# Will this change to a Trainium2 kernel pass its check?

The kernel runs 3 model parts in a row (internlm, longf, tinymoe) on the 8 cores of one Trainium2 chip. It is written with Tile and Bass and kept as a source tree under src/, which a build step joins into one file. The check builds it, runs it in the instruction-level simulator with the race detector on, and compares the outputs with a reference. The source before the change passes.

## The change

~~~diff
--- a/src/common/exchange.py
+++ b/src/common/exchange.py
@@ -9,18 +9,13 @@
         self.used += 1
         got = self.handle.remote_dma_broadcast_einops(out, src, remote_sem=sem, **pattern)
         self.handle.wait_inc(sem, got, acquire=[out])
-    def to_first(self, whole, landing, src):
+    def to_first(self, wholes, pairs):
         sem = self.handle.sems[self.used]
         self.used += 1
-        self.sent.append((sem, first.send(self.tc, self.handle, sem, landing, src), whole))
+        self.sent.append((sem, first.send(self.tc, self.handle, sem, pairs), wholes))
+        return self.sent[-1]
     def collect(self, store):
         first.collect(self.tc, self.handle, self.sent, store)
-    def gather_from(self, senders, out, src, pattern, landing):
-        sems = self.handle.sems[self.used : self.used + 2]
-        self.used += 2
-        got, gained = first.gather_from(self.tc, self.handle, senders, sems, out, src, pattern, landing)
-        self.handle.wait_inc(sems[0], got, acquire=[out[:, :senders]])
-        return sems[1], gained, out[:, senders:]
     def gather(self, out, src, pattern, **sizes):
         self._send(out, src, repeat=pattern, sizes=sizes)
     def scatter(self, out, src, pattern, **sizes):
--- a/src/common/first.py
+++ b/src/common/first.py
@@ -7,30 +7,25 @@
 def route(arm):
     phys = int(logical_to_physical_core_id(arm.logical - arm.logical % CORES, arm.node_id_4))
     return PhysicalAddress.from_phys(phys, node_id=arm.node_id_4), get_dma_mask_from_physical(arm.pa.phys, phys)
-def send(tc, handle, sem, landing, src):
-    gains = {}
+def send(tc, handle, sem, pairs):
+    gains = 0
     for rank, arm in arms(tc, ENGINE.Pool):
         if rank == 0:
-            handle.wait_entry_barrier(synchronizes=[landing(0)])
+            handle.wait_entry_barrier(synchronizes=[landing(0) for landing, _ in pairs])
             continue
         first, mask = route(arm)
-        handle.remote_dma(landing(rank), src, remote_sem=sem, pid=first.pnc, routing_id=first.rid, dma_engine_mask=mask)
-        gains[rank] = mask.bit_count()
-    return sum(gains.values())
-def gather_from(tc, handle, senders, sems, out, src, pattern, landing):
-    gains, got = 0, 0
-    for rank, arm in arms(tc, ENGINE.Pool):
-        if rank < senders:
-            got = handle.remote_dma_broadcast_einops(out, src, remote_sem=sems[0], repeat=pattern)
-        else:
-            first, mask = route(arm)
-            handle.remote_dma(landing(rank), src, remote_sem=sems[1], pid=first.pnc, routing_id=first.rid, dma_engine_mask=mask)
-            gains += mask.bit_count() if arm.logical < CORES else 0
-    return got * senders // CORES, gains
+        for landing, src in pairs:
+            handle.remote_dma(landing(rank), src, remote_sem=sem, pid=first.pnc, routing_id=first.rid, dma_engine_mask=mask)
+        gains += mask.bit_count() * len(pairs) if arm.logical < CORES else 0
+    return gains
+def on_first(tc, store):
+    for rank, _ in arms(tc, ENGINE.SP):
+        if rank == 0:
+            store()
 def collect(tc, handle, received, store):
     for rank, _ in arms(tc, ENGINE.Pool, ENGINE.SP, ENGINE.Activation):
         if rank == 0:
-            for sem, gain, landing in received:
-                handle.wait_inc(sem, gain, acquire=[landing])
+            for sem, gain, landings in received:
+                handle.wait_inc(sem, gain, acquire=landings)
             store()
 
--- a/src/common/program.py
+++ b/src/common/program.py
@@ -16,7 +16,7 @@
         self.turns = Banks(self.arena, [5, 4])
         self.mixes = Banks(self.arena, [5])
         self.heads = Banks(self.arena, [6, 7])
-        self.outputs = Banks(self.arena, [7])
+        self.outputs = Banks(self.arena, [7, 6])
         self.near = Banks(self.arena, [2, 3], width=2)
         self.scores = Banks(self.arena, [4, 5])
         self.sums = Banks(self.arena, [6, 7])
--- a/src/common/softmax.py
+++ b/src/common/softmax.py
@@ -1,13 +1,17 @@
 from src.common.types import ALU, FN, FREE
-def softmax(nc, weights, scores, scale, small):
-    low, bias, total, inverse = (small[:, n, :] for n in range(4))
+def exponents(nc, weights, scores, scale, small):
+    low, bias, total = (small[:, n, :] for n in range(3))
     for n, score in enumerate(scores):
         nc.vector.reduce_max(low[:, n : n + 1], score, axis=FREE, negate=True)
     nc.vector.tensor_single_scalar(bias, low, scale, ALU.mult)
     for n, score in enumerate(scores):
         one = slice(n, n + 1)
         nc.scalar.activation(weights[n], score, FN.Exp, bias=bias[:, one], scale=scale, accum_out=total[:, one])
-    nc.vector.reciprocal(inverse, total)
-    for n in range(len(scores)):
-        nc.vector.tensor_scalar_mul(weights[n], weights[n], inverse[:, n : n + 1])
+def normalize(nc, weights, small):
+    nc.vector.reciprocal(small[:, 3, :], small[:, 2, :])
+    for n, tile in enumerate(weights):
+        nc.vector.tensor_scalar_mul(tile, tile, small[:, 3, n : n + 1])
+def softmax(nc, weights, scores, scale, small):
+    exponents(nc, weights, scores, scale, small)
+    normalize(nc, weights, small)
 
--- a/src/internlm/attention.py
+++ b/src/internlm/attention.py
@@ -1,6 +1,6 @@
 from src.common.evac import copy
 from src.common.pe import chain, flip
-from src.common.softmax import softmax
+from src.common.softmax import exponents, normalize
 from src.common.types import BF16, F32, P
 from src.internlm.config import HEAD, QUERIES, SCALE, TILES
 BANK_TILES = 4
@@ -13,16 +13,22 @@
         k.nc.tensor.matmul(out[:, first:last, :], lhsT=query, rhs=keys[:, first:last, :], start=True, stop=last <= i)
     chain(k.nc, out[:, i, :], [(k.consts.ident[:], k.consts.upto[:])], start=False)
     return out
-def weigh(k, plan, i):
+def begin_weights(k, plan, i):
     scores = [score(k, plan, i, g)[:].rearrange("t j r -> t (j r)") for g in range(QUERIES)]
     tiles = plan.weighted[i] = [plan.weights.take() for _ in range(QUERIES)]
     flat = [t[:].rearrange("t j r -> t (j r)")[:, : (i + 1) * P] for t in tiles]
-    softmax(k.nc, flat, scores, SCALE, plan.small.take()[:])
+    plan.scored[i] = flat, plan.small.take()[:]
+    exponents(k.nc, flat, scores, SCALE, plan.scored[i][1])
+def end_weights(k, plan, i):
+    normalize(k.nc, *plan.scored[i])
+def weigh(k, plan, i):
+    begin_weights(k, plan, i)
+    end_weights(k, plan, i)
 def flip_weights(k, plan, i):
-    count, last = i + 1, i == TILES - 1
-    turned, turns = plan.weightsT.take(), k.pairs if last else k.turns
-    for g, engine in enumerate(("act" if last else "dve", "act")):
-        bank = turns.take("turn", [P, count, P], BF16)
+    count = i + 1
+    turned = plan.weightsT.take()
+    for g, engine in enumerate(("dve", "act")):
+        bank = k.turns.take("turn", [P, count, P], BF16)
         flip(k.nc, bank, [plan.weighted[i][g][:, j, :] for j in range(count)], k.consts.ident)
         copy(k.nc, engine, turned[:, :count, g, :], bank[:])
     plan.weighted[i] = turned
--- a/src/internlm/config.py
+++ b/src/internlm/config.py
@@ -11,6 +11,7 @@
 WEIGHTS = (("w_q", QUERIES * HEAD), ("w_k", HEAD), ("w_v", HEAD))
 CHUNKS = 2
 ANGLE_PARTS = (range(1), range(1, TILES))
-COLUMNS = 256
-READERS = 3
+READ = 768
+NEAR_COLUMNS = READ // 8
+FAR_COLUMNS = (WIDTH - READ) // 8
 
--- a/src/internlm/loads.py
+++ b/src/internlm/loads.py
@@ -1,6 +1,7 @@
 from src.common.stream import Load
 from src.common.types import P
 from src.internlm.config import ANGLE_PARTS, CHUNKS, QUERIES, STEPS, TILES, WEIGHTS
+from src.internlm.tokens import far_columns, near_columns
 def projection_loads(k, plan, c):
     size = STEPS // CHUNKS
     for (name, _), tile in zip(WEIGHTS, plan.w[c]):
@@ -21,7 +22,8 @@
     yield x[2]
     yield from angle_loads(k, plan, 1)
     yield from x[3:]
-def output_loads(k, plan):
-    src = k.ins["internlm_w_o"][:, :].rearrange("(r g p) n -> p r g n", g=QUERIES, p=P)
-    yield Load(plan.w_o, plan.w_o[:], src, "gpsimd")
+def output_loads(k, plan, core):
+    for tile, columns in ((plan.w_near, near_columns(core)), (plan.w_far, far_columns(core))):
+        src = k.ins["internlm_w_o"][:, columns].rearrange("(r g p) n -> p r g n", g=QUERIES, p=P)
+        yield Load(tile, tile[:], src, "gpsimd")
 
--- a/src/internlm/output.py
+++ b/src/internlm/output.py
@@ -1,19 +1,34 @@
-from src.common.first import collect
+from src.common.evac import copy
+from src.common.first import collect, on_first
 from src.common.pe import chain
-from src.common.types import ALU, CORES, F32, P
-from src.internlm.config import COLUMNS, QUERIES, READERS
-def project_out(k, link, plan, i):
-    out = k.outputs.take("proj", [P, COLUMNS], F32)
-    heads = [(r, g) for r in range(CORES) for g in range(QUERIES)]
-    chain(k.nc, out[:], [(plan.mix_all[i][:, r, g, :], plan.w_o[:, r, g, :]) for r, g in heads])
-    y = plan.y.take()
-    k.nc.vector.tensor_tensor(y[:], out[:], plan.x_own[:, i, :], ALU.add)
-    landing = lambda rank: plan.y_all[i][:, rank, :]
-    plan.landed[i] = link.gather_from(READERS, plan.y_all[i][:], y[:], "R t c -> S t R c", landing)
-def store_output(k, link, plan, tiles):
+from src.common.types import CORES, F32, P
+from src.internlm.config import QUERIES, READ
+def project_columns(k, plan, i, w, x):
+    out = k.outputs.take("proj", [P, x.shape[-1]], F32)
+    heads = [(plan.mix_all[i][:, r, g, :], w[:, r, g, :]) for r in range(CORES) for g in range(QUERIES)]
+    chain(k.nc, out[:], [(k.consts.ident[:], x), *heads])
+    return out
+def project_near(k, link, plan, i):
+    out, y = project_columns(k, plan, i, plan.w_near, plan.x_near[:, i, :]), plan.y.take()
+    copy(k.nc, "dve", y[:], out[:])
+    link.gather(plan.y_near[i][:], y[:], "R t c -> S t R c")
+def project_far(k, plan, i):
+    out = project_columns(k, plan, i, plan.w_far, plan.x_far[:, i, :])
+    copy(k.nc, "act", plan.y_far[i][:, 0, :], out[:])
+def send_far(link, plan, tiles):
+    def pair(i):
+        return lambda rank: plan.y_far[i][:, rank, :], plan.y_far[i][:, 0, :]
+    plan.landed[tiles] = link.to_first([plan.y_far[i][:, 1:, :] for i in tiles], [pair(i) for i in tiles])
+def store_near(k, plan, tiles):
     def store():
         for i in tiles:
-            rows = k.outs[0][i * P : (i + 1) * P, :]
-            k.nc.sync.dma_start(out=rows, in_=plan.y_all[i][:].rearrange("t r c -> t (r c)"))
-    collect(k.tc, link.handle, [plan.landed[i] for i in tiles], store)
+            rows = k.outs[0][i * P : (i + 1) * P, 0:READ]
+            k.nc.sync.dma_start(out=rows, in_=plan.y_near[i][:].rearrange("t r c -> t (r c)"))
+    on_first(k.tc, store)
+def store_far(k, link, plan, tiles):
+    def store():
+        for i in tiles:
+            rows = k.outs[0][i * P : (i + 1) * P, READ:]
+            k.nc.sync.dma_start(out=rows, in_=plan.y_far[i][:].rearrange("t r c -> t (r c)"))
+    collect(k.tc, link.handle, [plan.landed[tiles]], store)
 
--- a/src/internlm/plan.py
+++ b/src/internlm/plan.py
@@ -1,7 +1,7 @@
 from src.common.arena import A, B, C, D, Ring
 from src.common.memory import GATHERED, WORK, WORK_END, X_OWN, Y_ALL
 from src.common.types import BF16, CORES, F32, P
-from src.internlm.config import ANGLE_PARTS, CHUNKS, COLUMNS, HEAD, QUERIES, STEPS, TILES, TURNED, WEIGHTS, WIDTH
+from src.internlm.config import ANGLE_PARTS, CHUNKS, FAR_COLUMNS, HEAD, NEAR_COLUMNS, QUERIES, STEPS, TILES, TURNED, WEIGHTS, WIDTH
 ORDER = (1, 2, 3, 4, 0)
 class Plan:
     def __init__(self, k):
@@ -16,10 +16,16 @@
                 at += size * width * 2
         self.xT = Ring(a, "xT", [P, STEPS, P], BF16, D, 2, "attn1")
         self.mix_all = [a.sbuf("mix_all", [P, CORES, QUERIES, P], BF16, GATHERED + 4096 * i, "load-proj1") for i in tiles]
-        self.w_o = a.sbuf("w_o", [P, CORES, QUERIES, COLUMNS], BF16, D + 28_672, "load-proj1")
-        self.y = Ring(a, "y", [P, COLUMNS], BF16, B + 24_576, 3, "proj1-attn2")
-        self.x_own = a.sbuf("x_own", [P, TILES, COLUMNS], BF16, X_OWN, "load-proj1")
-        self.y_all = [a.sbuf("y_all", [P, CORES, COLUMNS], BF16, Y_ALL + 4096 * ORDER.index(i), "load-attn2") for i in tiles]
+        s = k.area(D + 28_672, D + 36_864)
+        self.w_near = s.take("w_near", [P, CORES, QUERIES, NEAR_COLUMNS], BF16, "load-proj1")
+        self.w_far = s.take("w_far", [P, CORES, QUERIES, FAR_COLUMNS], BF16, "load-proj1")
+        self.y = Ring(a, "y", [P, NEAR_COLUMNS], BF16, B + 24_576, 3, "proj1-attn2")
+        s = k.area(X_OWN, Y_ALL)
+        self.x_near = s.take("x_near", [P, TILES, NEAR_COLUMNS], BF16, "load-proj1")
+        self.x_far = s.take("x_far", [P, TILES, FAR_COLUMNS], BF16, "load-proj1")
+        at = [Y_ALL + 4096 * ORDER.index(i) for i in tiles]
+        self.y_near = [a.sbuf("y_near", [P, CORES, NEAR_COLUMNS], BF16, at[i], "load-attn2") for i in tiles]
+        self.y_far = [a.sbuf("y_far", [P, CORES, FAR_COLUMNS], BF16, at[i] + 1536, "load-attn2") for i in tiles]
         self.junk = Ring(a, "junk", [P, WIDTH], BF16, A + 24_576, 1, "load")
         self.gain_wide = a.sbuf("gain_wide", [P, STEPS], F32, A + 28_672, "load")
         s = k.area(WORK, WORK_END)
@@ -38,7 +44,7 @@
         self.weightsT = s.ring("weightsT", [P, TILES, QUERIES, P], BF16, 1, "attn1")
         self.small = s.ring("small", [P, 4, QUERIES], F32, 4, "attn1")
         self.mix = s.ring("mix", [P, QUERIES, P], BF16, 3, "attn1")
-        self.flipped, self.projected, self.heads, self.weighted, self.landed = {}, {}, {}, {}, {}
+        self.flipped, self.projected, self.heads, self.scored, self.weighted, self.landed = {}, {}, {}, {}, {}, {}
     def angles_of(self, i):
         part = next(n for n, tiles in enumerate(ANGLE_PARTS) if i in tiles)
         return [t[:, i - ANGLE_PARTS[part][0], :] for t in self.angles[part]]
--- a/src/internlm/tokens.py
+++ b/src/internlm/tokens.py
@@ -3,8 +3,12 @@
 from src.common.norms import inverse_root, mean_square
 from src.common.pe import flip
 from src.common.types import BF16, P
-from src.internlm.config import CHUNKS, COLUMNS, EPS, STEPS, WIDTH
+from src.internlm.config import CHUNKS, EPS, FAR_COLUMNS, NEAR_COLUMNS, READ, STEPS, WIDTH
 HALF = STEPS // 2
+def near_columns(core):
+    return bass.ds(core * NEAR_COLUMNS, NEAR_COLUMNS)
+def far_columns(core):
+    return bass.ds(core * FAR_COLUMNS + READ, FAR_COLUMNS)
 def fold_gain(k, plan, c):
     size = STEPS // CHUNKS
     if c == 0:
@@ -17,7 +21,8 @@
     one = slice(i, i + 1)
     mean_square(k.nc, plan.mean_square[:, one], plan.x[i][:], WIDTH, plan.junk.take()[:])
     inverse_root(k.nc, plan.root[:, one], plan.mean_square[:, one], EPS, k.consts.half[:])
-    k.nc.gpsimd.tensor_copy(plan.x_own[:, i, :], plan.x[i][:, bass.ds(core * COLUMNS, COLUMNS)])
+    k.nc.gpsimd.tensor_copy(plan.x_near[:, i, :], plan.x[i][:, near_columns(core)])
+    k.nc.gpsimd.tensor_copy(plan.x_far[:, i, :], plan.x[i][:, far_columns(core)])
 def flip_tokens(k, plan, i):
     xT = plan.flipped[i] = plan.xT.take()
     blocks = plan.x[i][:].rearrange("t (p s) -> t s p", s=STEPS)
--- a/src/longf/config.py
+++ b/src/longf/config.py
@@ -14,7 +14,6 @@
 EPS = 1e-5
 WINDOW = 128
 FIRST_TILE = 1
-SOURCE_CORES = 3
 NEAR = 96
 NEAR_TILES = 3
 NEAR_PARTS = (512, 256)
--- a/src/longf/own.py
+++ b/src/longf/own.py
@@ -43,7 +43,7 @@
         h, b = divmod(s, BLOCKS)
         k.nc.tensor.transpose(bank[h * OWN : (h + 1) * OWN, b, :], plan.total[:, s, :], k.consts.ident[:])
     norm(k, plan, plan.y, bank[:].rearrange("p b c -> p (b c)"), plan.mid, "m")
-    link.to_first(plan.midT_all[:], lambda rank: plan.midT_all[:, rank], plan.y[:].rearrange("p (s t) -> p s t", s=STEPS))
+    link.to_first([plan.midT_all[:]], [(lambda rank: plan.midT_all[:, rank], plan.y[:].rearrange("p (s t) -> p s t", s=STEPS))])
 def store_output(k, plan):
     rows = k.outs[1][:, :].rearrange("(r t) (h c) -> h t r c", t=OWN, h=2)
     for h in range(2):
--- a/src/longf/tokens.py
+++ b/src/longf/tokens.py
@@ -1,9 +1,9 @@
 from src.common.evac import copy
 from src.common.pe import cut, flip
 from src.common.types import BF16, P
-from src.longf.config import FIRST_TILE, SOURCE_CORES, STEPS, TILES
+from src.longf.config import FIRST_TILE, STEPS, TILES
 def rows_of(before, j):
-    return before.y_all[FIRST_TILE + j][:, 0:SOURCE_CORES, :].rearrange("t r c -> t (r c)")
+    return before.y_near[FIRST_TILE + j][:].rearrange("t r c -> t (r c)")
 def flip_tokens(k, plan, before, j):
     plan.flipped[j] = plan.xT_last if j == TILES - 1 else plan.xT.take()
     bank = k.flips.take("flip", [P, STEPS, P], BF16)
--- a/src/main.py
+++ b/src/main.py
@@ -2,7 +2,7 @@
 from src.schedule import run
 EIGHT = ("core_a", "core_b", "hbm")
 def input_shard_spec():
-    columns = ("internlm_w_q", "internlm_w_k", "internlm_w_v", "internlm_w_o", "longf_w_up", "tinymoe_gates")
+    columns = ("internlm_w_q", "internlm_w_k", "internlm_w_v", "longf_w_up", "tinymoe_gates")
     experts = ("tinymoe_w_gate", "tinymoe_w_up", "tinymoe_w_down")
     spec = {name: (None, EIGHT) for name in columns} | {name: (EIGHT, None, None) for name in experts}
     return spec | {"longf_b_up": (EIGHT,), "longf_w_down": (EIGHT, None)}
--- a/src/schedule.py
+++ b/src/schedule.py
@@ -26,7 +26,7 @@
 from src.tinymoe.pipeline import Pipeline
 from src.tinymoe.plan import Plan as Plan3
 QUARTER = STEPS1 // 4
-LATER_SENDS = 14
+LATER_SENDS = 13
 class Schedule:
     def __init__(self, k):
         self.k, self.core, self.pool_core = k, k.nc.sync.partition_id(), k.nc.gpsimd.partition_id()
@@ -45,11 +45,11 @@
         self.k.stream.load(loads, self.mark)
     def begin(self):
         self.load(loads1.first_loads(self.k, self.one))
-        self.connect([t[:] for t in self.one.mix_all[:-1] + self.one.y_all[1:-1]], 3 * TILES1 - 5, spare=LATER_SENDS)
+        self.connect([t[:] for t in self.one.mix_all[:-1] + self.one.y_near[1:-1]], 2 * TILES1 - 3, spare=LATER_SENDS)
     def internlm(self):
         k, p = self.k, self.one
         return {
-            "load_w_o": lambda: self.load(loads1.output_loads(k, p)),
+            "load_w_o": lambda: self.load(loads1.output_loads(k, p, self.pool_core)),
             "stats": lambda i: tokens1.statistics(k, p, i, self.pool_core),
             "flip": lambda i: tokens1.flip_tokens(k, p, i),
             "fold": lambda c: tokens1.fold_gain(k, p, c),
@@ -57,16 +57,22 @@
             "turn": lambda i: qkv1.turn_heads(k, p, i),
             "flip_heads": lambda i: qkv1.flip_heads(k, p, i),
             "weigh": lambda i: attention1.weigh(k, p, i),
+            "begin_weights": lambda i: attention1.begin_weights(k, p, i),
+            "end_weights": lambda i: attention1.end_weights(k, p, i),
             "flip_weights": lambda i: attention1.flip_weights(k, p, i),
             "mix": lambda i: attention1.mix_values(k, self.link, p, i),
-            "output": lambda i: output1.project_out(k, self.link, p, i),
-            "store": lambda *tiles: output1.store_output(k, self.link, p, tiles),
+            "near_out": lambda i: output1.project_near(k, self.link, p, i),
+            "far_out": lambda i: output1.project_far(k, p, i),
+            "send_far": lambda *tiles: output1.send_far(self.link, p, tiles),
+            "store_near": lambda *tiles: output1.store_near(k, p, tiles),
+            "store_far": lambda *tiles: output1.store_far(k, self.link, p, tiles),
         }
     def longf(self):
         k, p = self.k, self.two
         def near_links():
-            last = (self.one.mix_all[-1], self.one.y_all[-1], self.one.y_all[0])
-            self.connect([t[:] for t in (p.near_mix_all, p.near_parts, p.near_sum, *last)], 8, "near")
+            one = self.one
+            arrivals = (p.near_mix_all, p.near_parts, p.near_sum, one.mix_all[-1], one.y_near[-1], one.y_near[0], *one.y_far)
+            self.connect([t[:] for t in arrivals], 7, "near")
         def last_links():
             arrivals = (p.mix_all, p.midT_all, p.parts, self.three.parts, self.three.y_all)
             self.connect([t[:] for t in arrivals], 6, "last")
--- a/src/score.py
+++ b/src/score.py
@@ -15,8 +15,13 @@
 weigh = step("weigh")
 flip_weights = step("flip_weights")
 mix = step("mix")
-output = step("output")
-store = step("store")
+begin_weights = step("begin_weights")
+end_weights = step("end_weights")
+near_out = step("near_out")
+far_out = step("far_out")
+send_far = step("send_far")
+store_near = step("store_near")
+store_far = step("store_far")
 late_consts = step("late_consts")
 near_consts = step("near_consts")
 flip2 = step("flip2")
@@ -49,33 +54,33 @@
 load_lift = step("load_lift")
 load_lower = step("load_lower")
 INTERNLM = (
-    stats(0), flip(0), stats(1), fold(0), fold(1), load_w_o(), load_biases(), load_rows(), load_lift(0),
+    stats(0), flip(0), stats(1), fold(0), fold(1), load_w_o(), load_biases(), load_rows(), load_lift(0, 0),
     project(0, 0), project(0, 1), flip(1), project(0, 2), project(0, 3), turn(0), stats(2), load_heads(),
     project(1, 0), project(1, 1), flip(2), project(1, 2), flip_heads(0), weigh(0), project(1, 3), turn(1), stats(3),
     project(2, 0), project(2, 1), flip_heads(1), flip_weights(0), flip(3), weigh(1), mix(0), project(2, 2), project(2, 3),
-    turn(2), late_consts(),
+    turn(2), stats(4), late_consts(),
     project(3, 0), flip_heads(2), flip_weights(1), project(3, 1), mix(1), weigh(2), flip(4), project(3, 2), project(3, 3),
     turn(3), flip_weights(2), project(4, 0), flip_heads(3), mix(2), weigh(3), project(4, 1), project(4, 2), project(4, 3),
-    flip_weights(3), mix(3), stats(4), output(1), output(2), turn(4), output(3),
+    flip_weights(3), turn(4), mix(3), flip_heads(4), begin_weights(4), near_out(1), near_out(2), end_weights(4), near_out(3),
 )
 CROSSING = (
-    links(0), flip2(0), flip2(1), flip_heads(4), weigh(4), project2(0), project2(1), flip_heads2(0), flip_heads2(1),
-    near_consts(),
+    links(0), near_consts(), flip2(0), project2(0), flip2(1), flip_heads2(0), project2(1), flip_weights(4), flip2(2), mark(1),
+    load_lift(0, 1, after=1), store_near(1, 2, 3), flip_heads2(1), project2(2), mix(4), flip_heads2(2),
 )
 LONGF = (
-    flip2(2), mark(1), load_lift(1, 0, after=1), store(1, 2, 3), project2(2), flip_heads2(2),
-    near_attend(0), flip_weights(4), near_attend(1), mix(4), near(0), near_attend(2), near_attend(3),
-    output(4), spread_norm(0), spread_norm(1), weigh2(0), output(0),
-    near(1), mark(2), load_lift(1, 1, after=2), load_lower(0, after=2), near(2), project2(3), near(3), near(4), near(5), near(6),
-    flip_heads2(3), weigh2(1), load_step_biases(), load_small(), flip_weights2(0), mix2(0),
-    near(7), links(1), spread_norm(2), spread_norm(3), weigh2(2), flip_weights2(1), mix2(1), load_own(),
-    near(8), load_lift(2, after=3), load_lower(1, after=3), store(4, 0), warm(2),
+    near_attend(0), near_attend(1), near(0), far_out(1), near_attend(2), near_attend(3),
+    near_out(4), spread_norm(0), spread_norm(1), weigh2(0), weigh2(1),
+    near(1), mark(2), load_lift(1, after=2), near(2), project2(3), far_out(2), far_out(3), near(3), near(4), near(5), near(6),
+    flip_heads2(3), weigh2(2), flip_weights2(0), mix2(0), flip_weights2(1), mix2(1), spread_norm(2), spread_norm(3),
+    far_out(4), far_out(0), near_out(0), load_step_biases(), load_small(),
+    near(7), send_far(0, 1, 2, 3, 4), links(1), weigh2(3), flip_weights2(2), mix2(2), load_own(),
+    near(8), load_lift(2, after=3), load_lower(0, after=3), load_lower(1, after=3), store_near(4, 0),
+    store_far(0, 1, 2, 3, 4), flip_weights2(3), mix2(3), own(0),
 )
 TINYMOE = (
-    tokens3(0), tokens3(1), lift(0, 0), flip_weights2(2), weigh2(3), lift(0, 1), mix2(2), tokens3(2), lift(0, 2),
-    flip_weights2(3), lift(0, 3), mix2(3), own(0), gate(0), load_lift(3), lift(1, 0, 1, 2, 3), gate(1), load_lift(4),
-    load_lower(2), lower(0), load_lower(3), own(1), expert(2), load_lower(4), own(2), expert(3), expert(4),
+    tokens3(0), tokens3(1), lift(0, 0), lift(0, 1), tokens3(2), lift(0, 2), lift(0, 3), gate(0), load_lift(3), own(1),
+    lift(1), gate(1), own(2), lower(0), load_lower(2), load_lift(4), expert(2), load_lower(3), load_lower(4),
     own_lift(0), own_lift(1), own_lift(2), own_lower(0), own_lower(1), own_lower(2), own_lower(3), own_lower(4),
-    own_lower(5), own(3), lower(4), finish(0), own(4), finish(1), finish(2),
+    own_lower(5), own(3), expert(3), expert(4), own(4), lower(4), finish(0), finish(1), finish(2),
 )
 
--- a/src/tinymoe/output.py
+++ b/src/tinymoe/output.py
@@ -14,7 +14,7 @@
 def finish(k, link, plan):
     with k.nc.allow_low_precision(reason="sum of eight in f32, rounded once to the output type"):
         k.nc.vector.tensor_reduce(plan.total[:], plan.parts[:].rearrange("t r c -> t c r"), FREE, ALU.add)
-    link.to_first(plan.y_all[:], lambda rank: plan.y_all[:, rank, :], plan.total[:])
+    link.to_first([plan.y_all[:]], [(lambda rank: plan.y_all[:, rank, :], plan.total[:])])
 def store(k, plan):
     columns = k.outs[2][:, :].rearrange("t (r c) -> t r c", r=CORES)
     k.nc.sync.dma_start(out=columns[:, 0, :], in_=plan.total[:])
--- a/src/tinymoe/plan.py
+++ b/src/tinymoe/plan.py
@@ -18,20 +18,19 @@
             self.gate.append(a.sbuf("gate", [P, STEPS, HIDDEN], BF16, lift, lift_life))
             self.up.append(a.sbuf("up", [P, STEPS, HIDDEN], BF16, lift + MATRIX, lift_life))
             self.down.append(a.sbuf("down", [P, HIDDEN_STEPS, WIDTH], BF16, lower, lower_life))
-        s = k.area(Y_ALL, Y_ALL + 12_288)
+        s = k.area(WORK + 2048, WORK_END - 1760)
+        self.junk = a.sbuf("junk3", [TOKENS, SOURCE_WIDTH], BF16, s.at, "ffn2")
+        self.gated = s.ring("gated", [P, HIDDEN_STEPS, TOKENS], F32, 2, "moe-moe2")
+        self.lifted = s.ring("lifted", [P, HIDDEN_STEPS, TOKENS], F32, 2, "moe-moe2")
         self.hT = s.take("hT", [P, STEPS, TOKENS], BF16, "moe-moe2")
         self.root = s.take("root3", [P, TOKENS], F32, "moe-moe2")
         self.factor = s.take("factor", [P, EXPERTS, TOKENS], F32, "moe-moe2")
-        self.gated = s.ring("gated", [P, HIDDEN_STEPS, TOKENS], F32, 2, "moe-moe2")
-        self.lifted = s.ring("lifted", [P, HIDDEN_STEPS, TOKENS], F32, 2, "moe-moe2")
-        self.hidden = s.ring("hidden3", [P, HIDDEN_STEPS, TOKENS], BF16, 2, "moe-moe2")
-        s = k.area(WORK + 13_824, WORK_END - 1760)
         self.mean_square = s.take("mean_square3", [TOKENS, 1], F32, "moe")
         self.scale = s.take("scale3", [TOKENS, 1], F32, "moe")
         self.high = s.take("high", [TOKENS, 1], BF16, "moe")
         self.low = s.take("low", [TOKENS, 1], F32, "moe")
         self.scales = s.take("scales", [TOKENS, 2, TOKENS], BF16, "moe")
-        self.junk = a.sbuf("junk3", [TOKENS, SOURCE_WIDTH], BF16, D, "moe")
+        self.hidden = k.area(D, D + 1536).ring("hidden3", [P, HIDDEN_STEPS, TOKENS], BF16, 2, "moe-moe2")
         s = k.area(Y_ALL - 256, Y_ALL)
         self.gain = s.take("gain3", [P, STEPS // 2, 2], BF16, "attn2-moe2")
         self.gates = s.take("gates", [TOKENS, EXPERTS], BF16, "attn2-moe2")
~~~

## Review

The change splits the InternLM output into near and far columns, moves memory and reorders the score. How does schedule.py connect the exchanges, gate the order and run the steps?

~~~text
$ cat -n src/schedule.py | sed -n '1,80p'
1	from contextlib import ExitStack
2	from src import score
3	from src.common.exchange import exchange
4	from src.common.pe import keep_warm
5	from src.common.program import Program
6	from src.common.types import F32, P
7	from src.internlm import attention as attention1
8	from src.internlm import loads as loads1
9	from src.internlm import output as output1
10	from src.internlm import qkv as qkv1
11	from src.internlm import tokens as tokens1
12	from src.internlm.config import STEPS as STEPS1
13	from src.internlm.config import TILES as TILES1
14	from src.internlm.plan import Plan as Plan1
15	from src.longf import attention as attention2
16	from src.longf import loads as loads2
17	from src.longf import near, own
18	from src.longf import qkv as qkv2
19	from src.longf import tokens as tokens2
20	from src.longf.config import TILES as TILES2
21	from src.longf.plan import Plan as Plan2
22	from src.tinymoe import experts as experts3
23	from src.tinymoe import loads as loads3
24	from src.tinymoe import output as output3
25	from src.tinymoe import tokens as tokens3
26	from src.tinymoe.pipeline import Pipeline
27	from src.tinymoe.plan import Plan as Plan3
28	QUARTER = STEPS1 // 4
29	LATER_SENDS = 14
30	class Schedule:
31	    def __init__(self, k):
32	        self.k, self.core, self.pool_core = k, k.nc.sync.partition_id(), k.nc.gpsimd.partition_id()
33	        self.one, self.two, self.three = Plan1(k), Plan2(k), Plan3(k)
34	        self.links = ExitStack()
35	        self.link = self.mark = None
36	        self.steps = self.internlm() | self.longf() | self.tinymoe()
37	    def connect(self, outs, sends, stream=None, spare=0):
38	        self.links.close()
39	        self.link = self.links.enter_context(exchange(self.k.tc, outs, sends, stream, spare))
40	    def play(self, steps):
41	        for step in steps:
42	            self.mark = step.after
43	            self.steps[step.name](*step.numbers)
44	    def load(self, loads):
45	        self.k.stream.load(loads, self.mark)
46	    def begin(self):
47	        self.load(loads1.first_loads(self.k, self.one))
48	        self.connect([t[:] for t in self.one.mix_all[:-1] + self.one.y_all[1:-1]], 3 * TILES1 - 5, spare=LATER_SENDS)
49	    def internlm(self):
50	        k, p = self.k, self.one
51	        return {
52	            "load_w_o": lambda: self.load(loads1.output_loads(k, p)),
53	            "stats": lambda i: tokens1.statistics(k, p, i, self.pool_core),
54	            "flip": lambda i: tokens1.flip_tokens(k, p, i),
55	            "fold": lambda c: tokens1.fold_gain(k, p, c),
56	            "project": lambda i, q: qkv1.project(k, p, i, range(q * QUARTER, (q + 1) * QUARTER)),
57	            "turn": lambda i: qkv1.turn_heads(k, p, i),
58	            "flip_heads": lambda i: qkv1.flip_heads(k, p, i),
59	            "weigh": lambda i: attention1.weigh(k, p, i),
60	            "flip_weights": lambda i: attention1.flip_weights(k, p, i),
61	            "mix": lambda i: attention1.mix_values(k, self.link, p, i),
62	            "output": lambda i: output1.project_out(k, self.link, p, i),
63	            "store": lambda *tiles: output1.store_output(k, self.link, p, tiles),
64	        }
65	    def longf(self):
66	        k, p = self.k, self.two
67	        def near_links():
68	            last = (self.one.mix_all[-1], self.one.y_all[-1], self.one.y_all[0])
69	            self.connect([t[:] for t in (p.near_mix_all, p.near_parts, p.near_sum, *last)], 8, "near")
70	        def last_links():
71	            arrivals = (p.mix_all, p.midT_all, p.parts, self.three.parts, self.three.y_all)
72	            self.connect([t[:] for t in arrivals], 6, "last")
73	        group = attention2.near_group()
74	        tile = attention2.tile_group
75	        near_steps = (
76	            lambda: near.begin_projection(k, p, self.one),
77	            lambda: near.end_projection(k, p),
78	            lambda: near.norm_mid(k, p, tokens2.flip_tokens(k, p, self.one, TILES2 - 1)),
79	            lambda: near.flip_mid(k, p),
80	            lambda: near.lift(k, p),
~~~

These lines showed the near and last links and the connect of 8 sends that becomes 7. The diff places tiles by offsets such as WORK, X_OWN, Y_ALL and D, and the offsets need the bases A to D and the rule by which two tiles may share bytes. How do Arena, Ring and area() treat life spans and overlap?

~~~text
$ cat -n src/common/arena.py | sed -n '1,64p'
1	from math import prod
2	from src.common.types import BYTES
3	SLOT = 36_864
4	A, B, C, D = (n * SLOT for n in range(4))
5	SMALL = 4 * SLOT
6	END = 212_800
7	BANK = 2048
8	PHASES = ("load", "attn1", "proj1", "attn2", "crit2", "ffn2", "moe", "moe2", "out")
9	def size_of(shape, dtype):
10	    return -(-prod(shape[1:]) * BYTES[dtype] // 32) * 32
11	class Arena:
12	    def __init__(self, tc, stack):
13	        self.pool = stack.enter_context(tc.sbuf_pool(name="arena", bufs=1))
14	        self.banks = stack.enter_context(tc.psum_pool(name="banks", bufs=1))
15	        self.spots = []
16	        self.count = 0
17	    def fresh(self, name):
18	        self.count += 1
19	        return f"{name}_{self.count}"
20	    def claim(self, name, at, size, life):
21	        first, last = (PHASES.index(x) for x in (life.split("-") * 2)[:2])
22	        assert at % 32 == 0 and at + size <= END, (name, at, size)
23	        for other, lo, hi, since, until in self.spots:
24	            clash = at < hi and lo < at + size and first <= until and since <= last
25	            assert not clash, f"{name} and {other} share bytes"
26	        self.spots.append((name, at, at + size, first, last))
27	    def put(self, name, shape, dtype, at):
28	        label = self.fresh(name)
29	        return self.pool.tile(list(shape), dtype, name=label, tag=label, offset=at)
30	    def sbuf(self, name, shape, dtype, at, life):
31	        self.claim(name, at, size_of(shape, dtype), life)
32	        return self.put(name, shape, dtype, at)
33	    def psum(self, name, shape, dtype, bank):
34	        assert bank + -(-prod(shape[1:]) * BYTES[dtype] // BANK) <= 8, name
35	        label = self.fresh(name)
36	        return self.banks.tile(list(shape), dtype, name=label, tag=label, offset=bank * BANK)
37	class Area:
38	    def __init__(self, arena, start, end):
39	        self.arena, self.at, self.end = arena, start, end
40	    def _room(self, name, shape, dtype, count=1):
41	        at = self.at
42	        self.at += size_of(shape, dtype) * count
43	        assert self.at <= self.end, f"{name} ends at {self.at}, past {self.end}"
44	        return at
45	    def take(self, name, shape, dtype, life):
46	        return self.arena.sbuf(name, shape, dtype, self._room(name, shape, dtype), life)
47	    def ring(self, name, shape, dtype, count, life):
48	        return Ring(self.arena, name, shape, dtype, self._room(name, shape, dtype, count), count, life)
49	class Banks:
50	    def __init__(self, arena, banks, width=1):
51	        self.arena, self.places, self.turn = arena, banks[::width], 0
52	    def take(self, name, shape, dtype):
53	        bank = self.places[self.turn % len(self.places)]
54	        self.turn += 1
55	        return self.arena.psum(name, shape, dtype, bank)
56	class Ring:
57	    def __init__(self, arena, name, shape, dtype, at, count, life):
58	        self.arena, self.name, self.shape, self.dtype, self.at, self.count, self.turn = arena, name, list(shape), dtype, at, count, 0
59	        self.size = size_of(shape, dtype)
60	        arena.claim(name, at, self.size * count, life)
61	    def take(self):
62	        at = self.at + self.size * (self.turn % self.count)
63	        self.turn += 1
64	        return self.arena.put(self.name, self.shape, self.dtype, at)
~~~

What lay at w_o, x_own, y_all, y and the work area, with which sizes and lives?

~~~text
$ cat -n src/internlm/plan.py | sed -n '1,44p'
1	from src.common.arena import A, B, C, D, Ring
2	from src.common.memory import GATHERED, WORK, WORK_END, X_OWN, Y_ALL
3	from src.common.types import BF16, CORES, F32, P
4	from src.internlm.config import ANGLE_PARTS, CHUNKS, COLUMNS, HEAD, QUERIES, STEPS, TILES, TURNED, WEIGHTS, WIDTH
5	ORDER = (1, 2, 3, 4, 0)
6	class Plan:
7	    def __init__(self, k):
8	        a = k.arena
9	        tiles = range(TILES)
10	        self.x = [a.sbuf("x", [P, WIDTH], BF16, C + 4096 * i, "load-attn1") for i in tiles]
11	        size, at, self.w = STEPS // CHUNKS, C + 20_480, []
12	        for c in range(CHUNKS):
13	            self.w.append([])
14	            for name, width in WEIGHTS:
15	                self.w[c].append(a.sbuf(name, [P, size, width], BF16, at, "load-attn1"))
16	                at += size * width * 2
17	        self.xT = Ring(a, "xT", [P, STEPS, P], BF16, D, 2, "attn1")
18	        self.mix_all = [a.sbuf("mix_all", [P, CORES, QUERIES, P], BF16, GATHERED + 4096 * i, "load-proj1") for i in tiles]
19	        self.w_o = a.sbuf("w_o", [P, CORES, QUERIES, COLUMNS], BF16, D + 28_672, "load-proj1")
20	        self.y = Ring(a, "y", [P, COLUMNS], BF16, B + 24_576, 3, "proj1-attn2")
21	        self.x_own = a.sbuf("x_own", [P, TILES, COLUMNS], BF16, X_OWN, "load-proj1")
22	        self.y_all = [a.sbuf("y_all", [P, CORES, COLUMNS], BF16, Y_ALL + 4096 * ORDER.index(i), "load-attn2") for i in tiles]
23	        self.junk = Ring(a, "junk", [P, WIDTH], BF16, A + 24_576, 1, "load")
24	        self.gain_wide = a.sbuf("gain_wide", [P, STEPS], F32, A + 28_672, "load")
25	        s = k.area(WORK, WORK_END)
26	        self.gain = s.take("gain", [P, STEPS], BF16, "load-attn1")
27	        self.angles = [
28	            [s.take(name, [P, len(part), HEAD // 2], BF16, "load-attn1") for name in ("cos", "sin")] for part in ANGLE_PARTS
29	        ]
30	        self.root = s.take("root", [P, TILES], F32, "load-attn1")
31	        self.mean_square = s.take("mean_square", [P, TILES], F32, "load-attn1")
32	        self.raw = s.ring("raw", [P, TURNED, HEAD], BF16, 1, "attn1")
33	        self.qk = s.ring("qk", [P, TURNED, HEAD], BF16, 1, "attn1")
34	        self.part = s.ring("part", [P, 2, TURNED, HEAD], BF16, 1, "attn1")
35	        self.qkT = s.take("qkT", [P, TILES, TURNED, P], BF16, "attn1")
36	        self.v = s.take("v", [P, TILES, HEAD], BF16, "attn1")
37	        self.weights = s.ring("weights", [P, TILES, P], BF16, 2, "attn1")
38	        self.weightsT = s.ring("weightsT", [P, TILES, QUERIES, P], BF16, 1, "attn1")
39	        self.small = s.ring("small", [P, 4, QUERIES], F32, 4, "attn1")
40	        self.mix = s.ring("mix", [P, QUERIES, P], BF16, 3, "attn1")
41	        self.flipped, self.projected, self.heads, self.weighted, self.landed = {}, {}, {}, {}, {}
42	    def angles_of(self, i):
43	        part = next(n for n, tiles in enumerate(ANGLE_PARTS) if i in tiles)
44	        return [t[:, i - ANGLE_PARTS[part][0], :] for t in self.angles[part]]
~~~

TinyMoE tiles move from Y_ALL to the work area. Which tiles of the LongFormer plan lie in the same bytes, and until when?

~~~text
$ cat -n src/longf/plan.py | sed -n '1,70p'
1	from src.common.arena import D
2	from src.common.memory import BIASES, EARLY, GATHERED, LATE, WEIGHTS2, WORK, WORK_END, X_OWN, Y_ALL
3	from src.common.types import BF16, CORES, F32, P
4	from src.longf.config import HALF, HEADS, HIDDEN_STEPS, NEAR, NEAR_TILES, NORMS, OWN, QKV, ROWS, STEPS, TILES, TOKENS, WIDTH
5	class Plan:
6	    def __init__(self, k):
7	        a = k.arena
8	        s = k.area(WEIGHTS2, X_OWN)
9	        self.w_qkv = s.take("w2_qkv", [P, STEPS, QKV], BF16, "load-attn2")
10	        self.w_o = s.take("w2_o", [P, STEPS, WIDTH], BF16, "load-ffn2")
11	        self.w_up = s.take("w2_up", [P, STEPS, HIDDEN_STEPS * P], BF16, "load-ffn2")
12	        self.w_down = s.take("w2_down", [P, HIDDEN_STEPS, WIDTH], BF16, "load-ffn2")
13	        s = k.area(BIASES, WORK)
14	        self.rows = s.take("rows", [ROWS, WIDTH], BF16, "load-ffn2")
15	        self.b_up = s.take("b_up", [HIDDEN_STEPS, P], BF16, "load-ffn2")
16	        self._attention(k)
17	        self._near(k)
18	        self._own(k)
19	    def _attention(self, k):
20	        s = k.area(EARLY, LATE)
21	        self.weights = s.ring("weights2", [P, 3, P], BF16, 4, "attn2-crit2")
22	        self.weightsT = s.ring("weights2T", [P, 3, P], BF16, 4, "attn2-crit2")
23	        self.small = s.ring("small2", [P, 4, HEADS], F32, 4, "attn2-crit2")
24	        self.qkv = s.take("qkv2", [P, TILES, QKV], BF16, "attn2-crit2")
25	        self.qkT = s.take("qk2T", [P, 2, TOKENS], BF16, "attn2-crit2")
26	        s = k.area(WORK, WORK_END - 1760)
27	        self.mix = s.take("mix2", [P, TOKENS], BF16, "attn2-ffn2")
28	        self.mix_all = s.take("mix2_all", [P, CORES, OWN], BF16, "attn2-ffn2")
29	        self.near_wide = s.take("near_wide", [NEAR, WIDTH], BF16, "crit2")
30	        self.scored, self.weighted, self.flipped = {}, {}, {}
31	    def _near(self, k):
32	        s = k.area(LATE, LATE + 24_576)
33	        self.xT = s.ring("x2T", [P, STEPS, P], BF16, 2, "attn2")
34	        self.near_mix = s.take("near_mix", [P, NEAR], BF16, "attn2-crit2")
35	        self.near_mix_all = s.take("near_mix_all", [P, CORES, NEAR], BF16, "attn2-crit2")
36	        self.near_mask = s.take("near_mask", [NEAR, NEAR_TILES * P], BF16, "attn2-crit2")
37	        self.picks = [s.take("pick", [P, NEAR], BF16, "attn2-crit2") for _ in range(2)]
38	        self.near_hidden = s.take("near_hidden", [P, HIDDEN_STEPS, NEAR], BF16, "crit2")
39	        self.near_mid = s.take("near_mid", [NEAR, WIDTH], BF16, "crit2")
40	        self.near_midT = s.take("near_midT", [P, STEPS, NEAR], BF16, "crit2")
41	        self.near_part = s.take("near_part", [NEAR, WIDTH], BF16, "crit2")
42	        columns = WIDTH // CORES
43	        self.near_parts = s.take("near_parts", [NEAR, CORES, columns], BF16, "attn2-crit2")
44	        self.near_sum = s.take("near_sum", [NEAR, CORES, columns], F32, "attn2-crit2")
45	        self.near_total = s.take("near_total", [NEAR, columns], F32, "crit2")
46	        s = k.area(D + 1536, GATHERED)
47	        self.norms = s.take("norms", [P, len(NORMS), WIDTH], BF16, "attn2-ffn2")
48	        self.xT_last = k.arena.sbuf("x2T_last", [P, STEPS, P], BF16, GATHERED + 10_240, "ffn2")
49	        s = k.area(WORK_END - 1760, WORK_END)
50	        self.near_y = s.take("near_y", [NEAR, WIDTH], BF16, "crit2-out")
51	        self.scratch = s.ring("scratch2", [P, 24], F32, 2, "crit2-ffn2")
52	    def _own(self, k):
53	        s = k.area(Y_ALL + 12_288, BIASES)
54	        self.part = s.take("part2", [P, CORES, STEPS, OWN], BF16, "ffn2")
55	        self.mid = s.take("mid2", [P, HALF], BF16, "ffn2")
56	        self.midT = s.take("mid2T", [P, STEPS, OWN], BF16, "ffn2")
57	        s = k.area(X_OWN, Y_ALL)
58	        self.sum = s.take("sum2", [P, HALF], F32, "ffn2")
59	        self.total = s.take("total2", [P, STEPS, OWN], BF16, "ffn2")
60	        s = k.area(WEIGHTS2, WEIGHTS2 + 4608)
61	        self.hidden = s.take("hidden2", [P, HIDDEN_STEPS, TOKENS], BF16, "ffn2-out")
62	        self.wide = s.take("wide2", [P, HALF], BF16, "ffn2-out")
63	        self.y = s.take("y2", [P, HALF], BF16, "ffn2-out")
64	        s = k.area(GATHERED + 12_288, GATHERED + 20_480)
65	        self.midT_all = s.take("mid2T_all", [P, CORES, STEPS, OWN], BF16, "attn2-ffn2")
66	        self.x_own = s.take("x2_own", [P, HALF], BF16, "attn2-ffn2")
67	        self.biases = s.take("biases", [P, HIDDEN_STEPS + STEPS], BF16, "attn2-ffn2")
68	        self.eighth = s.take("b_down_eighth", [P, STEPS], F32, "attn2-ffn2")
69	        s = k.area(D + 28_672, D + 36_864)
70	        self.parts = s.take("parts2", [P, CORES, STEPS * OWN], BF16, "attn2-ffn2")
~~~

The plans gave bytes and lives. A new hazard: x2T_last at GATHERED+10240 lies inside mix_all of tile 2 at GATHERED+8192, which far_out(2) reads after near(2). In longf/tokens.py line 8 chooses xT_last for the last tile, and schedule line 78 passes flip_tokens of TILES2 - 1 to norm_mid. When is the copy into xT_last made?

~~~text
$ cat -n src/longf/near.py | sed -n '1,65p'
1	from src.common.consts import MASKED, keep
2	from src.common.evac import copy
3	from src.common.norms import add_parts, layer_norm
4	from src.common.pe import chain, cut, flip
5	from src.common.types import ALU, BF16, F32, FN, P
6	from src.longf.config import EPS, HIDDEN_STEPS, NEAR, NEAR_PARTS, NORMS, ROW_DOWN, ROW_NORMS, ROW_O, ROWS, STEPS, WIDTH, WINDOW, WORKERS
7	from src.longf.tokens import rows_of
8	ARRIVED = 3
9	COLUMNS = (slice(0, NEAR_PARTS[0]), slice(NEAR_PARTS[0], WIDTH))
10	BANKS = [NEAR, 2 * NEAR_PARTS[0]]
11	def constants(k, plan):
12	    nc = k.nc
13	    for n, pick in enumerate(plan.picks):
14	        nc.gpsimd.memset(pick[:], 1.0)
15	        keep(nc, pick[:], -2, ALU.is_equal, n * P - 1, 1, 0.0)
16	    nc.gpsimd.memset(plan.near_mask[:], 0.0)
17	    keep(nc, plan.near_mask[:], 1, ALU.is_ge, WINDOW - 1, -2, MASKED)
18	    keep(nc, plan.near_mask[:], -1, ALU.is_ge, WINDOW + 1, 2, MASKED)
19	def wide_chain(k, out, pairs, start, stop, banks=COLUMNS):
20	    for columns in banks:
21	        chain(k.nc, out[:, columns], [(lhsT, rhs[:, columns]) for lhsT, rhs in pairs], start=start, stop=stop)
22	def begin_projection(k, plan, before):
23	    out = plan.near_out = k.near.take("near_out", BANKS, F32)
24	    bias = (k.consts.row(ROW_O, ROWS, NEAR), plan.rows[:])
25	    wide_chain(k, out, [bias, *((pick[:], rows_of(before, n)) for n, pick in enumerate(plan.picks))], True, False)
26	def spread_norm(k, plan, n):
27	    for columns, engine in zip(COLUMNS, ("act", "dve")):
28	        out = k.sums.take("spread", [P, columns.stop - columns.start], F32)
29	        chain(k.nc, out[:], [(k.consts.row(ROW_NORMS + n, ROWS, P), plan.rows[:, columns])])
30	        copy(k.nc, engine, plan.norms[:, n, columns], out[:])
31	def norm(k, plan, out, z, which, begun):
32	    gain, bias = (plan.norms[:NEAR, NORMS.index(f"{x}_{which}"), :] for x in "gb")
33	    layer_norm(k.nc, out, z, gain, bias, EPS, plan.scratch.take(), plan.near_wide[:], k.consts.half[:], begun)
34	def end_projection(k, plan):
35	    wide_chain(k, plan.near_out, [(plan.near_mix_all[:, r, :], plan.w_o[:, r, :]) for r in range(WORKERS)], False, True)
36	def norm_mid(k, plan, begun):
37	    norm(k, plan, plan.near_mid[:], plan.near_out[:, 0:WIDTH], "a", begun)
38	def flip_mid(k, plan):
39	    bank = k.flips.take("flip", [P, STEPS, NEAR], BF16)
40	    flip(k.nc, bank, cut(plan.near_mid[:]), k.consts.ident)
41	    copy(k.nc, "dve", plan.near_midT[:], bank[:])
42	def lift(k, plan):
43	    bank = k.sums.take("near_hidden", [P, HIDDEN_STEPS, NEAR], F32)
44	    ones = k.consts.ident[0:HIDDEN_STEPS, 0:HIDDEN_STEPS].unsqueeze(2).to_broadcast([HIDDEN_STEPS, HIDDEN_STEPS, NEAR])
45	    k.nc.tensor.matmul(bank[:], lhsT=plan.b_up[:], rhs=ones, start=True, stop=False)
46	    for f in range(HIDDEN_STEPS):
47	        pairs = [(plan.w_up[:, s, f * P : (f + 1) * P], plan.near_midT[:, s, :]) for s in range(STEPS)]
48	        chain(k.nc, bank[:, f, :], pairs, start=False, stop=f == HIDDEN_STEPS - 1)
49	    k.nc.scalar.activation(plan.near_hidden[:], bank[:], FN.Gelu_apprx_tanh)
50	def begin_lower(k, plan):
51	    out = plan.near_down = k.near.take("near_down", BANKS, F32)
52	    bias = (k.consts.row(ROW_DOWN, ROWS, NEAR, k.consts.eighth), plan.rows[:])
53	    wide_chain(k, out, [bias, (k.consts.eighth[:NEAR, :NEAR], plan.near_mid[:])], True, False)
54	def lower(k, link, plan):
55	    pairs = [(plan.near_hidden[:, f, :], plan.w_down[:, f, :]) for f in range(HIDDEN_STEPS)]
56	    for columns, engine in zip(COLUMNS, ("act", "dve")):
57	        wide_chain(k, plan.near_down, pairs, False, True, [columns])
58	        copy(k.nc, engine, plan.near_part[:, columns], plan.near_down[:, columns])
59	    link.scatter(plan.near_parts[:], plan.near_part[:], "R t (S c) -> S t R c")
60	def sum_parts(k, link, plan):
61	    add_parts(k.nc, plan.near_total[:], plan.near_parts[:])
62	    link.gather(plan.near_sum[:], plan.near_total[:], "R t c -> S t R c")
63	def finish(k, plan):
64	    arrived = lambda: k.marks.pass_by(k.nc.vector, ARRIVED)
65	    norm(k, plan, plan.near_y[:], plan.near_sum[:].rearrange("t r c -> t (r c)"), "m", arrived)
~~~

The near steps are printed; the copy itself sits in longf/tokens.py. Does the returned function hold the copy into xT_last, and with which engine?

~~~text
$ cat -n src/longf/tokens.py | sed -n '1,11p'
1	from src.common.evac import copy
2	from src.common.pe import cut, flip
3	from src.common.types import BF16, P
4	from src.longf.config import FIRST_TILE, SOURCE_CORES, STEPS, TILES
5	def rows_of(before, j):
6	    return before.y_all[FIRST_TILE + j][:, 0:SOURCE_CORES, :].rearrange("t r c -> t (r c)")
7	def flip_tokens(k, plan, before, j):
8	    plan.flipped[j] = plan.xT_last if j == TILES - 1 else plan.xT.take()
9	    bank = k.flips.take("flip", [P, STEPS, P], BF16)
10	    flip(k.nc, bank, cut(rows_of(before, j)), k.consts.ident)
11	    return lambda: copy(k.nc, "dve", plan.flipped[j][:], bank[:])
~~~

Lines 10 to 11 of longf/tokens.py and lines 36 to 37 of longf/near.py place the DVE copy into xT_last inside near(2), ahead of far_out(2) in the score. How do the docs treat two live tiles with overlapping offsets: by waiting, refusing, or only checking reads?

~~~text
$ grep -rnE 'offset=|overlap.*tile|tile.*overlap|tag=.*slot|released? (when|after|at|by)|another tensor|deadlock' docs
(library or docs, not printed)
~~~

The search pointed to the section on tile offsets in programming-models/02-tile.md, from line 48 on. What follows when an older tile is used after a newer one was written on those bytes?

~~~text
$ cat -n docs/trainium-docs/programming-models/02-tile.md | sed -n '44,74p'
(library or docs, not printed)
~~~

Line 48 of 02-tile.md, on tiles placed with offset=, holds a first write back until the last use of the tiles written before on those bytes, so xT_last waits for far_out(2). Does src/ fix the instruction order, or may Tile's scheduler move far_out(2) ahead of project2(3)?

~~~text
$ grep -rnE 'schedule|order|priority|TileContext|in_order' src
src/main.py:2:from src.schedule import run
src/schedule.py:161:    with tc.manual_schedule():
src/common/program.py:3:from src.common.order import Marks
src/build.py:179:    order, begun = [], set()
src/build.py:185:            if x not in begun and (x in m.strong or not any(needs(x, y, set()) for y in begun - set(order))):
src/build.py:187:        order.append(name)
src/build.py:193:    for name in order:
src/build.py:202:    print(f"{target.name}: {len(order)} modules, {len(out)} lines")
~~~

Schedule line 161 wraps the run in tc.manual_schedule(). A PE reader of xT_last that comes before far_out(2) would close the cycle. Does project in longf/qkv.py read plan.flipped[3] with the tensor engine?

~~~text
$ cat -n src/longf/qkv.py | sed -n '1,14p'
1	from src.common.evac import copy
2	from src.common.pe import chain, flip
3	from src.common.types import BF16, F32, P
4	from src.longf.config import HEAD, HEADS, QKV, ROW_QKV, ROWS, STEPS
5	WIDE = HEADS * HEAD
6	def project(k, plan, j):
7	    out = k.sums.take("qkv2", [P, QKV], F32)
8	    bias = (k.consts.row(ROW_QKV, ROWS, P), plan.rows[:, 0:QKV])
9	    chain(k.nc, out[:], [bias, *((plan.flipped[j][:, s, :], plan.w_qkv[:, s, :]) for s in range(STEPS))])
10	    copy(k.nc, "act", plan.qkv[:, j, :], out[:])
11	def flip_heads(k, plan, j):
12	    bank = k.flips.take("flip", [P, 2, P], BF16)
13	    flip(k.nc, bank, [plan.qkv[:, j, n * WIDE : (n + 1) * WIDE] for n in range(2)], k.consts.ident)
14	    copy(k.nc, "dve", plan.qkT[:, :, j * P : (j + 1) * P], bank[:])
~~~

qkv.py line 9 reads flipped[3] through chain. Whether the build keeps the written order decides between a refused cycle and a run. What do the docs say of manual_schedule and the order of instructions on an engine?

~~~text
$ grep -rnE manual_schedule docs/trainium-docs/programming-models/02-tile.md
(library or docs, not printed)
~~~

02-tile.md line 184 shows that inside a manual_schedule region without engines= every engine issues in written order. The layer norm receives the xT_last copy as the callback begun. Does layer_norm in common/norms.py call begun within near(2), so that the copy precedes project2(3)?

~~~text
$ grep -rnE 'begun|def layer_norm' src/common/norms.py
13:def layer_norm(nc, out, z, gain, bias, eps, scratch, wide, half, begun=None):
17:    if begun:
18:        begun()
27:def layer_norm_pairs(nc, out, z, gain, bias, eps, scratch, wide, half):
~~~

norms.py lines 17 to 18 call begun inside layer_norm, and line 161 of schedule.py enters manual_schedule without an engine list, so a cycle closes. The cycle over x2T_last and mix_all of tile 2 rests on read lines; marked loads were not followed and stay open. Does the check stop on that cycle?

## Verdict

1. The change splits the output projection. far_out(2), which reads all of mix_all[2], now stands in LONGF after near(2) and project2(3); before, output(2) stood in INTERNLM.
2. Bytes: mix_all[2] occupies GATHERED+8192 to GATHERED+12288 (internlm/plan.py 18). x2T_last starts at GATHERED+10240 (longf/plan.py 48). The arena compares declared lives, load-proj1 and ffn2, so it accepts this.
3. Writer: near(2) calls norm_mid with the DVE copy into xT_last (schedule.py 78, longf/tokens.py 8 to 11, norms.py 17 to 18). Tile makes that first write wait for the last use of mix_all[2], now in far_out(2).
4. Reader: project2(3) reads flipped[3], which is xT_last, through chain (longf/qkv.py 9), ahead of far_out(2). manual_schedule (schedule.py 161) keeps the written order on every engine.
5. Cycle: copy waits for far_out(2), far_out(2) stands behind project2(3) on PE, project2(3) waits for the copy. This weighs most and fires in the build.
6. Other hazards: the link counts, 7 + 13, 7 and 6 sends, fit the score. The moved TinyMoE tiles pass the arena's claims. Marked loads, slot reuse, the entry barrier on y_far and bank order remain open and weigh less.

Forecast: deadlock.

## The check

~~~text
tile_stack_internlm_longf_tinymoe.py: 38 modules, 1379 lines
E   concourse.bass_interp.DeadlockException: Deadlock detected!
E   Tile gates_111_225 (needed by I-4115, InstRemoteWaitInc from src/common/stream.py:19) is waiting for a slot of tag 'gates_111' (without tag= or offset=, a tile's tag is its name) of pool 'arena' (bufs=1); live tiles on the bytes of that tag's free slots: x_far_26_140.
E   Tile x2T_last_71_185 (needed by I-1423, InstTensorCopy from src/common/evac.py:6) is waiting for a slot of tag 'x2T_last_71' (without tag= or offset=, a tile's tag is its name) of pool 'arena' (bufs=1); live tiles on the bytes of that tag's free slots: mix_all_20_134.
E   If tiles on the same bytes must be live at the same time, give one of them other bytes, for example with offset= or a larger ring window.
Core 0 deadlocked waiting for tile slot gates_111_225 (space=SB, bytes=4096, tag=Some("gates_111_arena_97")) in I-4115
Core 0 deadlocked waiting for tile slot x2T_last_71_185 (space=SB, bytes=196608, tag=Some("x2T_last_71_arena_97")) in I-1423
(cores stuck: [0]; every core's waits and its program are in check.log)
1 failed
~~~

## Finding the cause

The build named two tile slots: x2T_last waiting for mix_all_20, and gates waiting for x_far at stream.py line 19. Does the load at stream.py wait for x_far in its own right, or behind the first cycle?

~~~text
$ cat -n src/common/stream.py | sed -n '1,23p'
1	from dataclasses import dataclass
2	from itertools import cycle, groupby
3	from typing import Any
4	@dataclass(frozen=True)
5	class Load:
6	    tile: Any
7	    out: Any
8	    src: Any
9	    queue: str = "sync"
10	class Stream:
11	    def __init__(self, tc, marks, ring=48, soft=8):
12	        self.tc, self.nc, self.marks, self.count = tc, tc.nc, marks, 0
13	        self.hard = cycle([tc.alloc_semaphore(f"stream_{n}") for n in range(ring)])
14	        self.soft = cycle([tc.alloc_semaphore(f"soft_{n}") for n in range(soft)])
15	    def load(self, loads, mark=None):
16	        for _, group in groupby(loads, key=lambda load: id(load.tile)):
17	            group = [(next(self.soft if load.queue == "gpsimd" else self.hard), load) for load in group]
18	            self.count += 1
19	            with self.tc.tile_critical(name=f"load_{self.count}", done={(sem, 16): [load.tile] for sem, load in group}):
20	                if mark is not None:
21	                    self.marks.hold(getattr(self.nc, group[0][1].queue), mark)
22	                for sem, load in group:
23	                    getattr(self.nc, load.queue).dma_start(out=load.out, in_=load.src).then_inc(sem, 16)
~~~

The stream lines lean on the marks. What orders does common/order.py set between a mark and a load?

~~~text
$ cat -n src/common/order.py | sed -n '1,8p'
1	class Marks:
2	    def __init__(self, tc):
3	        self.tc, self.sems = tc, {}
4	    def pass_by(self, engine, n):
5	        self.sems[n] = self.tc.alloc_semaphore(f"mark_{n}")
6	        engine.nop().then_inc(self.sems[n], 1)
7	    def hold(self, queue, n):
8	        queue.wait_ge(self.sems[n], 1)
~~~

The fix may move one step of the score. Which steps stand between near_attend(3) and near(3) in src/score.py?

~~~text
$ cat -n src/score.py | sed -n '54,85p'
54	load_lift = step("load_lift")
55	load_lower = step("load_lower")
56	INTERNLM = (
57	    stats(0), flip(0), stats(1), fold(0), fold(1), load_w_o(), load_biases(), load_rows(), load_lift(0, 0),
58	    project(0, 0), project(0, 1), flip(1), project(0, 2), project(0, 3), turn(0), stats(2), load_heads(),
59	    project(1, 0), project(1, 1), flip(2), project(1, 2), flip_heads(0), weigh(0), project(1, 3), turn(1), stats(3),
60	    project(2, 0), project(2, 1), flip_heads(1), flip_weights(0), flip(3), weigh(1), mix(0), project(2, 2), project(2, 3),
61	    turn(2), stats(4), late_consts(),
62	    project(3, 0), flip_heads(2), flip_weights(1), project(3, 1), mix(1), weigh(2), flip(4), project(3, 2), project(3, 3),
63	    turn(3), flip_weights(2), project(4, 0), flip_heads(3), mix(2), weigh(3), project(4, 1), project(4, 2), project(4, 3),
64	    flip_weights(3), turn(4), mix(3), flip_heads(4), begin_weights(4), near_out(1), near_out(2), end_weights(4), near_out(3),
65	)
66	CROSSING = (
67	    links(0), near_consts(), flip2(0), project2(0), flip2(1), flip_heads2(0), project2(1), flip_weights(4), flip2(2), mark(1),
68	    load_lift(0, 1, after=1), store_near(1, 2, 3), flip_heads2(1), project2(2), mix(4), flip_heads2(2),
69	)
70	LONGF = (
71	    near_attend(0), near_attend(1), near(0), far_out(1), near_attend(2), near_attend(3),
72	    near_out(4), spread_norm(0), spread_norm(1), weigh2(0), weigh2(1),
73	    near(1), mark(2), load_lift(1, after=2), near(2), project2(3), far_out(2), far_out(3), near(3), near(4), near(5), near(6),
74	    flip_heads2(3), weigh2(2), flip_weights2(0), mix2(0), flip_weights2(1), mix2(1), spread_norm(2), spread_norm(3),
75	    far_out(4), far_out(0), near_out(0), load_step_biases(), load_small(),
76	    near(7), send_far(0, 1, 2, 3, 4), links(1), weigh2(3), flip_weights2(2), mix2(2), load_own(),
77	    near(8), load_lift(2, after=3), load_lower(0, after=3), load_lower(1, after=3), store_near(4, 0),
78	    store_far(0, 1, 2, 3, 4), flip_weights2(3), mix2(3), own(0),
79	)
80	TINYMOE = (
81	    tokens3(0), tokens3(1), lift(0, 0), lift(0, 1), tokens3(2), lift(0, 2), lift(0, 3), gate(0), load_lift(3), own(1),
82	    lift(1), gate(1), own(2), lower(0), load_lower(2), load_lift(4), expert(2), load_lower(3), load_lower(4),
83	    own_lift(0), own_lift(1), own_lift(2), own_lower(0), own_lower(1), own_lower(2), own_lower(3), own_lower(4),
84	    own_lower(5), own(3), expert(3), expert(4), own(4), lower(4), finish(0), finish(1), finish(2),
85	)
~~~

Before far_out(2) moves, the other users of the bytes of mix_all must be known. Which instructions name x2_own, biases, eighth and midT_all, and where are they placed?

~~~text
$ grep -rnE 'GATHERED|plan\.(x_own|biases|eighth|midT_all)\b' src
src/tinymoe/plan.py:2:from src.common.memory import GATHERED, WORK, WORK_END, Y_ALL
src/tinymoe/plan.py:37:        s = k.area(GATHERED, GATHERED + 10_240)
src/internlm/plan.py:2:from src.common.memory import GATHERED, WORK, WORK_END, X_OWN, Y_ALL
src/internlm/plan.py:18:        self.mix_all = [a.sbuf("mix_all", [P, CORES, QUERIES, P], BF16, GATHERED + 4096 * i, "load-proj1") for i in tiles]
src/common/memory.py:11:GATHERED = D + 8192
src/longf/plan.py:2:from src.common.memory import BIASES, EARLY, GATHERED, LATE, WEIGHTS2, WORK, WORK_END, X_OWN, Y_ALL
src/longf/plan.py:46:        s = k.area(D + 1536, GATHERED)
src/longf/plan.py:48:        self.xT_last = k.arena.sbuf("x2T_last", [P, STEPS, P], BF16, GATHERED + 10_240, "ffn2")
src/longf/plan.py:64:        s = k.area(GATHERED + 12_288, GATHERED + 20_480)
src/longf/own.py:18:    norm(k, plan, plan.mid, out[:], plan.x_own, "a")
src/longf/own.py:19:    k.nc.vector.tensor_single_scalar(plan.eighth[:], plan.biases[:, HIDDEN_STEPS:], 1.0 / CORES, ALU.mult)
src/longf/own.py:24:    link.gather(plan.midT_all[:], plan.midT[:], "R p s t -> S p R s t")
src/longf/own.py:27:    chain(k.nc, bank[:], [(plan.w_up[:, s, f * P : (f + 1) * P], plan.midT_all[:, :, s, :]) for s in range(STEPS)])
src/longf/own.py:28:    k.nc.scalar.activation(plan.hidden[:, f, :], bank[:], FN.Gelu_apprx_tanh, bias=plan.biases[:, f : f + 1])
src/longf/own.py:32:    sums, bias = bank[:].rearrange("p (r t) -> p r t", t=OWN), plan.eighth[:, s : s + 1]
src/longf/own.py:46:    link.to_first([plan.midT_all[:]], [(lambda rank: plan.midT_all[:, rank], plan.y[:].rearrange("p (s t) -> p s t", s=STEPS))])
src/longf/own.py:52:        k.nc.scalar.dma_start(out=rows[h][:, 1:, :], in_=plan.midT_all[half, 1:].rearrange("p r s t -> p r (s t)"))
src/longf/loads.py:30:        yield Load(plan.biases, plan.biases[:, columns], k.ins[f"longf_{name}"][:].rearrange("(s p) -> p s", p=P), "gpsimd")
src/longf/loads.py:36:            k.nc.sync.dma_start(out=plan.x_own[h * OWN : (h + 1) * OWN, :], in_=rows[:, h * HALF : (h + 1) * HALF])
~~~

longf/plan.py 65 to 68, printed earlier, places the four. The log holds further waits of Tile's scheduler. Which waits does check.log name besides those of x2T_last and gates?

~~~text
$ grep -rnE 'waiting for|x2T_last|mix_all_2|x_far' check.log
2:Core 0, ins I-1426, InstTensorScalarPtr from src/common/norms.py:20 deadlocked waiting for instruction I-1423, InstTensorCopy from src/common/evac.py:6 to start in instruction I-1426
3:Core 0, ins I-1427, InstActivation from src/common/norms.py:23 deadlocked waiting for instruction I-1426, InstTensorScalarPtr from src/common/norms.py:20 to complete in instruction I-1427
4:Core 0, ins I-1428, InstActivation from src/common/norms.py:23 deadlocked waiting for instruction I-1426, InstTensorScalarPtr from src/common/norms.py:20 to complete in instruction I-1428
5:Core 0, ins I-1428, InstActivation from src/common/norms.py:23 deadlocked waiting for instruction I-1427, InstActivation from src/common/norms.py:23 to start in instruction I-1428
6:Core 0, ins I-1429, InstTensorTensor from src/common/norms.py:25 deadlocked waiting for instruction I-1427, InstActivation from src/common/norms.py:23 to complete in instruction I-1429
7:Core 0, ins I-1429, InstTensorTensor from src/common/norms.py:25 deadlocked waiting for instruction I-1426, InstTensorScalarPtr from src/common/norms.py:20 to start in instruction I-1429
8:Core 0, ins I-1430, InstTensorTensor from src/common/norms.py:26 deadlocked waiting for instruction I-1429, InstTensorTensor from src/common/norms.py:25 to complete in instruction I-1430
9:Core 0, ins I-1431, InstTensorTensor from src/common/norms.py:25 deadlocked waiting for instruction I-1428, InstActivation from src/common/norms.py:23 to complete in instruction I-1431
10:Core 0, ins I-1431, InstTensorTensor from src/common/norms.py:25 deadlocked waiting for instruction I-1430, InstTensorTensor from src/common/norms.py:26 to start in instruction I-1431
11:Core 0, ins I-1432, InstTensorTensor from src/common/norms.py:26 deadlocked waiting for instruction I-1431, InstTensorTensor from src/common/norms.py:25 to complete in instruction I-1432
12:Core 0, ins I-1435, InstMatmult from src/common/pe.py:6 deadlocked waiting for instruction I-1423, InstTensorCopy from src/common/evac.py:6 to complete in instruction I-1435
13:Core 0, ins I-1436, InstMatmult from src/common/pe.py:6 deadlocked waiting for instruction I-1423, InstTensorCopy from src/common/evac.py:6 to complete in instruction I-1436
14:Core 0, ins I-1436, InstMatmult from src/common/pe.py:6 deadlocked waiting for instruction I-1435, InstMatmult from src/common/pe.py:6 to start in instruction I-1436
15:Core 0, ins I-1437, InstMatmult from src/common/pe.py:6 deadlocked waiting for instruction I-1423, InstTensorCopy from src/common/evac.py:6 to complete in instruction I-1437
16:Core 0, ins I-1437, InstMatmult from src/common/pe.py:6 deadlocked waiting for instruction I-1436, InstMatmult from src/common/pe.py:6 to start in instruction I-1437
17:Core 0, ins I-1438, InstMatmult from src/common/pe.py:6 deadlocked waiting for instruction I-1423, InstTensorCopy from src/common/evac.py:6 to complete in instruction I-1438
[cut]
~~~

The printed lines show the matmuls I-1435 to I-1437 waiting for the copy I-1423 to complete; I-4115 from stream.py line 19 waits for bytes on which x_far is live. Does moving far_out(2) ahead of near(1) remove both waits?

The message names x2T_last, needed by the copy I-1423, waiting while mix_all_20 is live. x2T_last lies at GATHERED+10240 (longf/plan.py 48), inside mix_all of tile 2, GATHERED+8192 to +12288 (internlm/plan.py 18). The copy belongs to near(2). Line 73 of score.py puts near(2) and project2(3) ahead of far_out(2), the last reader of mix_all[2]. On PE the project2(3) matmuls, among them I-1435 to I-1437, wait for I-1423, and the matmuls of far_out(2) are written behind them; I-1423 waits for far_out(2). The gates load waits for x_far, whose bytes far_out(4) and far_out(0) also read later on the blocked PE queue, so it follows from the first cycle. Splitting output(2) and moving its far part to line 73 set this off.

~~~diff
--- a/src/score.py
+++ b/src/score.py
@@ -69,8 +69,8 @@
 )
 LONGF = (
     near_attend(0), near_attend(1), near(0), far_out(1), near_attend(2), near_attend(3),
-    near_out(4), spread_norm(0), spread_norm(1), weigh2(0), weigh2(1),
-    near(1), mark(2), load_lift(1, after=2), near(2), project2(3), far_out(2), far_out(3), near(3), near(4), near(5), near(6),
+    near_out(4), spread_norm(0), spread_norm(1), weigh2(0), weigh2(1), far_out(2),
+    near(1), mark(2), load_lift(1, after=2), near(2), project2(3), far_out(3), near(3), near(4), near(5), near(6),
     flip_heads2(3), weigh2(2), flip_weights2(0), mix2(0), flip_weights2(1), mix2(1), spread_norm(2), spread_norm(3),
     far_out(4), far_out(0), near_out(0), load_step_biases(), load_small(),
     near(7), send_far(0, 1, 2, 3, 4), links(1), weigh2(3), flip_weights2(2), mix2(2), load_own(),
~~~

The build likely gets past the scheduler, since the last read of mix_all[2] then precedes the first write of x2T_last on the way through PE, and the gates load follows. The run likely matches the reference; the entry barrier on y_far and slot reuse were not fully traced.

~~~text
tile_stack_internlm_longf_tinymoe.py: 38 modules, 1379 lines
Relative error of output 0 in the simulator: 3.731e-03
Relative error of output 1 in the simulator: 7.226e-03
Relative error of output 2 in the simulator: 8.276e-03
1 passed
~~~

## Why

In src/longf/plan.py x2T_last starts at GATHERED+10240, inside mix_all of tile 2 (GATHERED+8192 to GATHERED+12288, src/internlm/plan.py). The changed src/score.py put near(2), whose copy I-1423 writes x2T_last, and project2(3), whose matmuls read it, ahead of far_out(2), which reads mix_all[2]. Tile's scheduler stopped at the build: I-1423 waited for bytes on which mix_all_20 was live, and matmuls I-1435 to I-1437 waited for I-1423, with the matmuls of far_out(2) written behind project2(3) on PE. Moving far_out(2) alone ahead of near(1) made the check pass, which bears this out; the gates wait on x_far vanished with it. The order failed with the last reader of mix_all[2] written after project2(3), and held with it before near(2), as output(2) stood originally and far_out(2) stands in the version that passed.

Read before the verdict: src/schedule.py:1-80, src/common/arena.py:1-64, src/internlm/plan.py:1-44, src/longf/plan.py:1-70, src/longf/near.py:1-65, src/longf/tokens.py:1-11, docs/trainium-docs/programming-models/02-tile.md:44-74, src/longf/qkv.py:1-14.
